# Will this change to a Trainium2 kernel pass its check?

The kernel runs 4 model parts in a row (aimv2, gmlpb, mamba370, rnnt) on the 8 cores of one Trainium2 chip. It is written with Tile and Bass and kept as a source tree under src/, which a build step joins into one file. The check builds it, runs it in the instruction-level simulator with the race detector on, and compares the outputs with a reference. The source before the change passes.

## The change

~~~diff
--- a/src/common/exchange.py
+++ b/src/common/exchange.py
@@ -1,9 +1,28 @@
+from concourse import mybir
+from concourse.replica_groups import get_cc_xor_peer_info
+CORES = [list(range(8))]
+ENGINES = 3 * 16 + 4 * 8
 def send(k, *moves):
-    with k.tc.collective(replica_groups=[list(range(8))], shared_outs=[m[0] for m in moves], sems=len(moves)) as cc:
+    with k.tc.collective(replica_groups=CORES, shared_outs=[m[0] for m in moves], sems=len(moves)) as cc:
         for sem, (out, src, pattern) in zip(cc.sems, moves):
             pattern, *sizes = pattern.split(";")
             how = "rearrange" if "S" in pattern.split("->")[0] else "repeat"
             sizes = {name: int(n) for name, n in (s.split("=") for s in sizes)}
             count = cc.remote_dma_broadcast_einops(out, src, remote_sem=sem, sizes=sizes or None, **{how: pattern})
             cc.wait_inc(sem, count, acquire=[out])
+def to_first(k, *sets):
+    with k.tc.collective(replica_groups=CORES, shared_outs=[s[0] for s in sets], sems=len(sets), stream="outputs", alternate_barrier_sems=True) as cc:
+        for arm in k.tc.SwitchCoreId([mybir.EngineType.Pool], n=128):
+            rank = arm.logical % 8
+            peer = get_cc_xor_peer_info(arm.logical, rank, node_id_4=arm.node_id_4)
+            if rank == 0:
+                cc.wait_entry_barrier(synchronizes=[s[0] for s in sets])
+            for sem, (buffer, parts) in zip(cc.sems, sets):
+                for place, src in parts:
+                    if rank:
+                        cc.remote_dma(place(rank), src, remote_sem=sem, pid=peer.peer_pid, routing_id=peer.peer_routing_id, dma_engine_mask=peer.peer_dma_mask)
+                    else:
+                        k.nc.gpsimd.dma_start(out=place(0), in_=src)
+                if rank == 0:
+                    cc.wait_inc(sem, len(parts) * ENGINES, acquire=[buffer])
 
--- a/src/common/outputs.py
+++ b/src/common/outputs.py
@@ -4,7 +4,7 @@
     return k.tc.If(k.core == 0)
 def gather(k, *sources):
     out = [k.nc.dram_tensor(name, [CORES, *t.shape], BF16) for name, t in sources]
-    exchange.send(k, *[(g[:], t, "R p f -> S R p f") for g, (_, t) in zip(out, sources)])
+    exchange.to_first(k, *[(g[:], [(lambda rank, g=g: g[rank], t)]) for g, (_, t) in zip(out, sources)])
     return out
 def store(k, out, g, rows):
     start = k.nc.sync.dma_start
@@ -15,7 +15,8 @@
             start(out=out[512:768, :].rearrange("(c r) f -> c r f", c=8), in_=g[:, AB:ABC, :])
 def gather_halves(k, y3):
     out = [k.nc.dram_tensor(f"y3_{h}", [CORES, 32, 512], BF16) for h in range(2)]
-    exchange.send(k, *[(g[:], y3[:, h, :], "R (j t) f -> S R t (j f);j=4") for h, g in enumerate(out)])
+    part = lambda g, h, j: (lambda rank: g[rank, :, 128 * j:128 * j + 128], y3[32 * j:32 * j + 32, h, :])
+    exchange.to_first(k, *[(g[:], [part(g, h, j) for j in range(4)]) for h, g in enumerate(out)])
     return out
 def store_halves(k, out, halves):
     with on_first(k):
~~~

## Review

The diff replaces exchange.send with exchange.to_first in gather and gather_halves and opens a collective with stream="outputs". This look asks where src/ calls gather, gather_halves, store, store_halves, collective, SwitchCoreId, and where a stream or alternate_barrier_sems is already named.

~~~text
$ grep -rnE 'gather|store_halves|outputs\.|exchange\.|collective|SwitchCoreId|stream|alternate_barrier|on_first' src
src/main.py:5:from src.common.stream import Stream
src/main.py:25:    k.stream = Stream(k, schedule.LOADS, schedule.SLOT)
src/aimv2/down.py:7:        k.stream.ready(nc.tensor, f"down{n}{f // 8}")
src/aimv2/down.py:20:            k.stream.ready(nc.tensor, f"down{n}{f // 8}")
src/aimv2/down.py:25:            k.stream.release(f"down{n}{j}", k.pe, c)
src/aimv2/project.py:11:            k.stream.ready(nc.tensor, f"wo{h // 4}")
src/aimv2/project.py:21:        k.stream.release(f"wo{j}", pe, c)
src/aimv2/dense.py:19:        k.stream.issue("wpg")
src/aimv2/dense.py:20:        k.stream.take(nc.vector)
src/aimv2/dense.py:29:                k.stream.issue(ISSUE[g])
src/aimv2/attention.py:28:        k.stream.issue("up4")
src/aimv2/attention.py:54:        k.stream.issue("gu5")
src/aimv2/attention.py:75:        k.stream.issue("wzv")
src/aimv2/gate_up.py:20:                k.stream.ready(nc.tensor, name)
src/aimv2/gate_up.py:29:                        k.stream.release(name, pe, c)
src/schedule.py:29:    exchange.send(k, (k["recv1a"][:], k["send1a"][:], turn), (k["recv1b"][:], k["send1b"][:], turn))
src/schedule.py:33:    exchange.send(k, (k["recv2"][:], k["gvn"][:].rearrange("p (s f) -> p s f", s=8), "R t S f -> S t R f"))
src/schedule.py:35:    exchange.send(k, (k["recv3"][:], k["send3"][:], "R f S q t -> S f R q t"))
src/schedule.py:37:    exchange.send(k, (k["recv4"][:], k["send4"][:], "R p q l -> S p R q l"))
src/schedule.py:39:    exchange.send(k, (k["recv5"][:], k["send5"][:], "R p S f l -> S p R f l"))
src/schedule.py:40:    y1, first = outputs.gather(k, ("y1_all", k["y1"][:]), ("y0_first", k["y0_0"][:]))
src/schedule.py:42:    rest, = outputs.gather(k, ("y0_rest", k["y0_1"][:]))
src/schedule.py:43:    outputs.store(k, outs[1], y1, ABC)
src/schedule.py:44:    y2, = outputs.gather(k, ("y2_all", k["y2"][:]))
src/schedule.py:45:    outputs.store(k, outs[0], first, ABC)
src/schedule.py:46:    outputs.store_last(k, outs[0], rest)
src/schedule.py:47:    outputs.store(k, outs[2], y2, AB)
src/schedule.py:48:    outputs.store_halves(k, outs[3], outputs.gather_halves(k, k["y3"]))
src/common/section.py:6:    k.stream.restart()
src/common/outputs.py:3:def on_first(k):
src/common/outputs.py:5:def gather(k, *sources):
src/common/outputs.py:7:    exchange.send(k, *[(g[:], t, "R p f -> S R p f") for g, (_, t) in zip(out, sources)])
src/common/outputs.py:11:    with on_first(k):
src/common/outputs.py:16:def gather_halves(k, y3):
src/common/outputs.py:18:    exchange.send(k, *[(g[:], y3[:, h, :], "R (j t) f -> S R t (j f);j=4") for h, g in enumerate(out)])
src/common/outputs.py:20:def store_halves(k, out, halves):
src/common/outputs.py:21:    with on_first(k):
src/common/outputs.py:26:    with on_first(k):
src/common/exchange.py:2:    with k.tc.collective(replica_groups=[list(range(8))], shared_outs=[m[0] for m in moves], sems=len(moves)) as cc:
src/gmlpb/dense_in.py:28:        k.stream.ready(nc.tensor, name)
(66 lines in all)
~~~

The grep showed the gathers at src/schedule.py:40, 42, 44 and 48, and schedule.py sends before them; no line names stream="outputs" or SwitchCoreId. This look, from that result, asks what order schedule.py gives computation, gathers and stores, and where outs and tiles are set.

~~~text
$ cat -n src/schedule.py | sed -n '1,60p'
1	from src.aimv2 import loads as aimv2_loads
2	from src.aimv2.attention import attention
3	from src.aimv2.dense import dense
4	from src.common import exchange, outputs, vectors
5	from src.common.dims import AB, ABC
6	from src.common.section import section
7	from src.gmlpb import loads as gmlpb_loads
8	from src.gmlpb.dense_out import dense_out
9	from src.gmlpb.spatial import spatial
10	from src.mamba370 import loads as mamba_loads
11	from src.mamba370.sequence import sequence
12	from src.rnnt.last import last
13	from src.rnnt import loads as rnnt_loads
14	LOADS = [*gmlpb_loads.POSITION, *aimv2_loads.FIRST, *mamba_loads.W_IN, *aimv2_loads.DOWN[0], *gmlpb_loads.W_IN, *gmlpb_loads.W_OUT,
15	         *aimv2_loads.DOWN[1], *mamba_loads.W_OUT[0], *rnnt_loads.GATES, *mamba_loads.W_OUT[1], *rnnt_loads.DENSE]
16	SLOT = [*range(14), 1,
17	        0, 2, 3,
18	        4, 5, 6,
19	        7, 8, 9, 10, 11,
20	        12, 13, 1,
21	        0, 2,
22	        7, 8, 9, 10,
23	        11, 3,
24	        7, 8, 0, 2, 11]
25	def run(k):
26	    outs = k.outs
27	    attention(k)
28	    turn = "R e S t -> S e R t"
29	    exchange.send(k, (k["recv1a"][:], k["send1a"][:], turn), (k["recv1b"][:], k["send1b"][:], turn))
30	    with section(k, "vectors"):
31	        vectors.turn(k, k.bank[4:6])
32	    dense(k)
33	    exchange.send(k, (k["recv2"][:], k["gvn"][:].rearrange("p (s f) -> p s f", s=8), "R t S f -> S t R f"))
34	    spatial(k)
35	    exchange.send(k, (k["recv3"][:], k["send3"][:], "R f S q t -> S f R q t"))
36	    dense_out(k)
37	    exchange.send(k, (k["recv4"][:], k["send4"][:], "R p q l -> S p R q l"))
38	    sequence(k)
39	    exchange.send(k, (k["recv5"][:], k["send5"][:], "R p S f l -> S p R f l"))
40	    y1, first = outputs.gather(k, ("y1_all", k["y1"][:]), ("y0_first", k["y0_0"][:]))
41	    last(k)
42	    rest, = outputs.gather(k, ("y0_rest", k["y0_1"][:]))
43	    outputs.store(k, outs[1], y1, ABC)
44	    y2, = outputs.gather(k, ("y2_all", k["y2"][:]))
45	    outputs.store(k, outs[0], first, ABC)
46	    outputs.store_last(k, outs[0], rest)
47	    outputs.store(k, outs[2], y2, AB)
48	    outputs.store_halves(k, outs[3], outputs.gather_halves(k, k["y3"]))
~~~

The last read gave the order: gather y1 and y0_first, last(k), then gathers and stores interleaved at lines 42-48; outs comes from k.outs, and the read did not show where tiles are set. This look, from the names in the diff, asks where lib/ defines the stream, barrier alternation, SwitchCoreId and peer info.

~~~text
$ grep -rnE 'def collective|alternate_barrier_sems|def SwitchCoreId|class SwitchCoreId|def get_cc_xor_peer_info|def wait_entry_barrier|def remote_dma\b|def wait_inc|remote_dma_broadcast_einops\(' lib/concourse
(library or docs, not printed)
~~~

The search pointed to lib/concourse/tile.py: the collective's description near 619, wait_inc at 727, remote_dma at 1108, and wait_entry_barrier at 1200. This look asks what remote_dma checks, orders and counts.

~~~text
$ cat -n lib/concourse/tile.py | sed -n '1108,1187p'
(library or docs, not printed)
~~~

Lines 1108-1139 showed remote_dma asking for the entry barrier wait and, for a send without local_sem, Tile freeing the source on DMA completion; the count per engine was shown only for the fused form. This look, from line 1200 of the same file, asks what wait_entry_barrier refuses, orders and marks as synchronized.

~~~text
$ cat -n lib/concourse/tile.py | sed -n '1200,1279p'
(library or docs, not printed)
~~~

Lines 1200-1209 showed that wait_entry_barrier waits on Pool and is meant for a core whose basic block does not begin with a transfer. The earlier search pointed to line 1917, where, for the signal order key, alternation is tied to stream being None. This look asks what stream="outputs" with alternate_barrier_sems=True gives as a key and barrier set.

~~~text
$ cat -n lib/concourse/tile.py | sed -n '1870,1949p'
(library or docs, not printed)
~~~

Lines 1890-1892 showed that the new key holds two sets of barrier semaphores, and line 1917 concerns the signal order key. The grep pointed at src/common/outputs.py for the readers of the gathered buffers. This look asks which engine stores each gather, under which branch, and which parts it reads.

~~~text
$ cat -n src/common/outputs.py | sed -n '1,32p'
1	from src.common import exchange
2	from src.common.dims import A, AB, ABC, BF16, CORES, D, SEQ
3	def on_first(k):
4	    return k.tc.If(k.core == 0)
5	def gather(k, *sources):
6	    out = [k.nc.dram_tensor(name, [CORES, *t.shape], BF16) for name, t in sources]
7	    exchange.send(k, *[(g[:], t, "R p f -> S R p f") for g, (_, t) in zip(out, sources)])
8	    return out
9	def store(k, out, g, rows):
10	    start = k.nc.sync.dma_start
11	    with on_first(k):
12	        start(out=out[0:480, :].rearrange("(i c j) f -> c i (j f)", c=CORES, j=SEQ), in_=g[:, 0:A, :].rearrange("c (i j) f -> c i (j f)", j=SEQ))
13	        start(out=out[480:512, :].rearrange("(c r) f -> c r f", c=8), in_=g[:, A:AB, :])
14	        if rows == ABC:
15	            start(out=out[512:768, :].rearrange("(c r) f -> c r f", c=8), in_=g[:, AB:ABC, :])
16	def gather_halves(k, y3):
17	    out = [k.nc.dram_tensor(f"y3_{h}", [CORES, 32, 512], BF16) for h in range(2)]
18	    exchange.send(k, *[(g[:], y3[:, h, :], "R (j t) f -> S R t (j f);j=4") for h, g in enumerate(out)])
19	    return out
20	def store_halves(k, out, halves):
21	    with on_first(k):
22	        for h, g in enumerate(halves):
23	            rows = out[240 * h:240 * h + 240, :].rearrange("(i c j) f -> c i (j f)", c=CORES, j=SEQ)
24	            k.nc.sync.dma_start(out=rows, in_=g[:, 0:30, :].rearrange("c (i j) f -> c i (j f)", j=SEQ))
25	def store_last(k, out, g):
26	    with on_first(k):
27	        for n in range(2):
28	            k.nc.sync.dma_start(out=out[768:1280, 512 * n:512 * n + 512].rearrange("(c r) f -> c r f", c=8), in_=g[:, D * n:D * n + D, :])
~~~

outputs.py showed store reading g through nc.sync in on_first's If, rows 0 to A, AB and ABC, and store_halves 30 rows per core. The grep printed k.stream.restart at src/common/section.py:6, which schedule.py uses around vectors. This look asks what a section brackets: engine order, barriers, or tile lifetimes.

~~~text
$ cat -n src/common/section.py | sed -n '1,40p'
1	from contextlib import contextmanager
2	@contextmanager
3	def section(k, name):
4	    for lane in k.lanes:
5	        lane.restart()
6	    k.stream.restart()
7	    k.used, k.early, done = {}, {}, {}
8	    with k.tc.tile_critical(name=name, done=done):
9	        yield
10	        ends = [(lane, lane.n) for lane in k.lanes if lane.n and lane not in k.loose]
11	        for tensor_name, tensor in k.used.items():
12	            for lane, count in k.early.get(tensor_name, ends):
13	                done.setdefault((lane.sem, count), []).append(tensor[:])
14	        for lane in k.lanes:
15	            if lane.n:
16	                done.setdefault((lane.sem, lane.n), [])
17	    k.used = None
18	def finished(k, names, *at):
19	    for n in [names] if isinstance(names, str) else names:
20	        k.early[n] = at
21	def behind(k):
22	    t = k["scrap"]
23	    k.dve(k.nc.vector.memset(t[0:1, 0:1], 0.0))
24	    k.act(k.nc.scalar.copy(t[32:33, 0:1], k["eps"][32:33, :]))
25	    if k.pool.n:
26	        k.pool.hold(k.nc.gpsimd)
27	        k.pool(k.nc.gpsimd.memset(t[64:65, 0:1], 0.0))
~~~

section.py:8-20 showed that tile_critical publishes each used tensor as done at lane counts, with finished() able to name earlier ones. Those lines concern the diff's sources y1, y0_0, y0_1, y2 and y3. This look asks where src/ allocates, writes and finishes them, and what uses their memory afterward.

~~~text
$ grep -rnE 'y[0-3](_[01])?"|y3|\.finished\(|finished\(k|Place\(|SIZE|def tile|\.free\(|alloc|ABC =|AB =|A =|dram_tensor|k\.core|\.lanes|loose' src
src/main.py:23:def tile_stack_aimv2_gmlpb_mamba370_rnnt_kernel(tc, ins, outs):
src/aimv2/down.py:13:    c = k.dve(k.nc.vector.tensor_tensor(k["y0_0"][:, cols], bank[0:ABC, :], k["x1_0"][:, cols], ALU.add))
src/aimv2/down.py:14:    finished(k, "y0_0", (k.dve, c))
src/aimv2/down.py:28:    finished(k, "y0_1", (k.dve, k.dve(k.nc.vector.tensor_tensor(k["y0_1"][:], bank[:], k["x1_1"][:], ALU.add))))
src/aimv2/project.py:51:    finished(k, ["xo_0", "xo_1", "gm_0", "gm_1"], (dve, c))
src/aimv2/plan.py:35:    "y0_0": (W + 12352, [ABC, DIM], BF16),
src/aimv2/plan.py:36:    "y0_1": (W + 14400, [128, 512], BF16),
src/aimv2/dense.py:53:        finished(k, "gvn", (k.dve, send))
src/aimv2/dense.py:65:        finished(k, ["wposT", "bank0", "bank1"], turned, (k.pe, last))
src/aimv2/dense.py:66:        finished(k, "bank2", (k.act, done[2]), (k.pe, last))
src/aimv2/attention.py:10:from src.common.lanes import Ring
src/aimv2/attention.py:89:        finished(k, "send1a", (k.dve, placed))
src/aimv2/attention.py:90:        finished(k, "send1b", (k.dve, end))
src/aimv2/attention.py:91:        finished(k, list(vectors.PLAN), (vector_lane, rows))
src/aimv2/attention.py:92:        finished(k, ["xo_0", "xo_1", "gm_0", "gm_1"], (own_lane, own))
src/aimv2/scores.py:3:from src.common.lanes import Ring
src/aimv2/gate_up.py:3:from src.common.lanes import Ring
src/schedule.py:40:    y1, first = outputs.gather(k, ("y1_all", k["y1"][:]), ("y0_first", k["y0_0"][:]))
src/schedule.py:42:    rest, = outputs.gather(k, ("y0_rest", k["y0_1"][:]))
src/schedule.py:44:    y2, = outputs.gather(k, ("y2_all", k["y2"][:]))
src/schedule.py:48:    outputs.store_halves(k, outs[3], outputs.gather_halves(k, k["y3"]))
src/common/section.py:4:    for lane in k.lanes:
src/common/section.py:10:        ends = [(lane, lane.n) for lane in k.lanes if lane.n and lane not in k.loose]
src/common/section.py:14:        for lane in k.lanes:
src/common/section.py:18:def finished(k, names, *at):
src/common/kit.py:3:from src.common.lanes import Lane
src/common/kit.py:24:        self.lanes = [*self.engine_lanes, *self.io]
src/common/kit.py:25:        self.loose = set(self.io)
src/common/outputs.py:4:    return k.tc.If(k.core == 0)
src/common/outputs.py:6:    out = [k.nc.dram_tensor(name, [CORES, *t.shape], BF16) for name, t in sources]
src/common/outputs.py:16:def gather_halves(k, y3):
src/common/outputs.py:17:    out = [k.nc.dram_tensor(f"y3_{h}", [CORES, 32, 512], BF16) for h in range(2)]
src/common/outputs.py:18:    exchange.send(k, *[(g[:], y3[:, h, :], "R (j t) f -> S R t (j f);j=4") for h, g in enumerate(out)])
src/common/arena.py:11:EXTRA = RING + SLOT * SLOTS
src/common/arena.py:15:        self.slab = nc.alloc_sbuf_tensor("arena", [128, TOTAL], mybir.dt.uint8)
src/common/arena.py:17:        self.bank = [nc.alloc_psum_tensor(f"bank{b}", [128, 512], F32) for b in range(8)]
src/common/arena.py:19:        return self.nc.alloc_sbuf_tensor_at(name, list(shape), dtype, offset=self.base + offset)
src/common/stream.py:2:from src.common.lanes import Lane
src/common/stream.py:11:        k.lanes += self.lane
src/common/stream.py:12:        k.loose |= set(self.lane)
(65 lines in all)
~~~

The grep showed y0_0 and y0_1 at fixed offsets (src/aimv2/plan.py:35-36) but printed no placement of y1, y2 or y3, so reuse of their memory stays open. The earlier search pointed to tile.py 619. This look asks when one collective's barrier or receive semaphore may meet another's increments.

~~~text
$ cat -n lib/concourse/tile.py | sed -n '606,670p'
(library or docs, not printed)
~~~

The earlier search put wait_inc at tile.py 727. This look asks how a count announced in one core's arm alone is treated there.

~~~text
$ cat -n lib/concourse/tile.py | sed -n '727,806p'
(library or docs, not printed)
~~~

Lines 756-759 showed that arms may announce different totals, with the join padding the others, so the unequal counts are allowed. The diff's ENGINES is 3*16 + 4*8 = 80; the earlier search pointed to lib/concourse/replica_groups.py:551. This look asks how many engines each peer's mask holds.

~~~text
$ cat -n lib/concourse/replica_groups.py | sed -n '535,614p'
(library or docs, not printed)
~~~

Lines 551-565 showed that core_id ^ rank names the group's first core and that the mask comes from get_dma_mask_from_physical; they did not show the engines per mask, so 80 stays open. The placement of y1, y2 and y3, the Pool work in last and k.core are also unread. Does the changed kernel pass with those points weighed as open?

## Verdict

1. The change replaces the broadcast to 8 cores in gather and gather_halves with sends to rank 0; rank 0 copies its own part. Before, exchange.send used the returned count and acquire=[out].
2. Stores (outputs.py:9-28) read g on nc.sync under k.core == 0. The new acquire=[buffer] covers remote arrivals; tile.py:756-759 pads the other arms at the join. Ordering of the local copy likely rests on Tile's ordinary tracking, unread.
3. Barrier increments: only rank 0 receives, so a sender may run ahead. For collectives without an entry on the same groups, stream and flag, tile.py:611-623 and 1892 give one token and, with the flag set, two sets in turn; a ready signal first lets land what has by then been announced on its own slots and on those of the previous collective with its token (on trn2 also on some earlier ones), settled ones aside. Every arm waits: the first transfer takes it (1136), rank 0 explicitly (1200-1209). The barrier's own steps were not read.
4. Layout: y3[32j:32j+32, h] goes to columns 128j of g[rank], matching "(j t) f -> t (j f)" with j=4; y3's allocation was not read.
5. Sources: without local_sem Tile tracks the sends' reads (tile.py:1121-1123); section.py:8-16 publishes writers. Later reuse of the bytes is open.
6. The weightiest risk is 3*16 + 4*8 = 80. Too high would likely deadlock, too low would likely race. replica_groups.py:576 gives 0xFFFF, 16 bits, for the HBM peer; 16 engines for the other same-die peers and 8 across D2D are likely but unread. Open, weighed as correct: passes.

Forecast: passes.

## The check

~~~text
tile_stack_aimv2_gmlpb_mamba370_rnnt.py: 50 modules, 1946 lines
Relative error of output 0 in the simulator: 3.386e-03
Relative error of output 1 in the simulator: 5.304e-03
Relative error of output 2 in the simulator: 7.124e-03
Relative error of output 3 in the simulator: 8.391e-03
1 passed
~~~

## What the pass rests on

The check showed that the changed kernel passes, with all four outputs within tolerance. Because seven of the cores receive nothing, the alternation of barrier sets is a candidate for what safety rests on. This look, from bass.py:1303 in the earlier search, asks where lib/ decides whether one barrier set would suffice.

~~~text
$ grep -rnE 'SETS_IN_TURN|alternate_barrier_sems|signal again|barrier.*(one round|twice|run ahead|runs ahead)' lib/concourse
(library or docs, not printed)
~~~

The engines per mask stayed open at the verdict, and ENGINES in the diff sums them for the seven senders; each wait's count is len(parts) * ENGINES. This look asks where lib/concourse/replica_groups.py sets the D2D mask and which branch of get_dma_mask_from_physical gives 16 or fewer engines.

~~~text
$ grep -rnE 'def get_dma_mask_from_physical|def dma_engine_bitmask|D2D|0xFFFF|0x[0-9A-Fa-f]{4}|crosses_d2d' lib/concourse/replica_groups.py
(library or docs, not printed)
~~~

The two searches pointed to bass.py:1768 and to the description of alternate_barrier_sems at tile.py:2363, and showed no line in replica_groups.py that gives a D2D engine count, so that count is not shown. This look, at tile.py:2338-2417 from that result, asks when one set of barrier semaphores is said not to be enough.

~~~text
$ cat -n lib/concourse/tile.py | sed -n '2338,2417p'
(library or docs, not printed)
~~~

Lines 2363-2369 showed that alternation is meant for bodies whose transfers leave some cores of a replica group untied to one another, and that it keeps a signal from counting for the barrier just before its own; the sets change at trace time, so a rolled loop's body or a tc.If arm needs an even number of such collectives. In to_first only rank 0 receives, so this case applies. This run asks whether one barrier set in stream outputs still passes.

The two barrier sets in turn guard the entry barrier. In to_first only rank 0 receives, so a sender that has passed one barrier waits for no other sender and can signal the next. With one set, that signal can be counted by a slower core still waiting at the previous barrier, in place of another core's signal. The wait could then be met by different increments. The race detector should likely report a SemaphoreRace on a barrier semaphore of stream outputs.

~~~diff
--- a/src/common/exchange.py
+++ b/src/common/exchange.py
@@ -11,7 +11,7 @@
             count = cc.remote_dma_broadcast_einops(out, src, remote_sem=sem, sizes=sizes or None, **{how: pattern})
             cc.wait_inc(sem, count, acquire=[out])
 def to_first(k, *sets):
-    with k.tc.collective(replica_groups=CORES, shared_outs=[s[0] for s in sets], sems=len(sets), stream="outputs", alternate_barrier_sems=True) as cc:
+    with k.tc.collective(replica_groups=CORES, shared_outs=[s[0] for s in sets], sems=len(sets), stream="outputs") as cc:
         for arm in k.tc.SwitchCoreId([mybir.EngineType.Pool], n=128):
             rank = arm.logical % 8
             peer = get_cc_xor_peer_info(arm.logical, rank, node_id_4=arm.node_id_4)
~~~

The kernel should build, and the run likely ends in a SemaphoreRace on an entry barrier semaphore, where a core's next ready signal can meet a wait of the previous barrier.

~~~text
tile_stack_aimv2_gmlpb_mamba370_rnnt.py: 50 modules, 1946 lines
E   concourse.bass_interp.WorkerRaceCondition: Worker process crashed during simulation: 1 (exit code 1), 2 (exit code 1), 3 (exit code 1), 4 (exit code 1), 5 (exit code 1), 6 (exit code 1), 7 (exit code 1), 8 (exit code 1)
E   Worker 1 raised bass_rust.SemaphoreRace: core 5 (I-4446) increments semaphore 254:monotonic_254 from 16 to 18 and is ordered neither after Pool (I-2756)'s wait for it >= 16 nor after core 0 (I-2745) (incremented it to 2), core 1 (I-2745) (incremented it to 4), core 6 (I-2745) (incremented it to 6), core 2 (I-2745) (incremented it to 8), core 5 (I-2745) (incremented it to 10), core 4 (I-2745) (incremented it to 12), core 3 (I-2745) (incremented it to 14), core 7 (I-2745) (incremented it to 16), which that wait counted: on hardware it may land first and be what that wait saw instead.
E   (The other workers' errors are in this exception's `raised`, and on stderr.)
1 failed
~~~

## Why

In `to_first` (src/common/exchange.py) seven cores send and only rank 0 receives, so no arrival at a sender holds back its next ready signal until every other core has passed the previous entry barrier. With `alternate_barrier_sems=True` the changed kernel passed. With that argument alone removed, worker 1 raised a SemaphoreRace on monotonic_254: by the message, core 5's increment from 16 to 18 was ordered neither after a Pool wait for at least 16 nor after the eight listed increments, one per core, which that wait counted. The runs do not isolate the count of 80 per part, rank 0's explicit entry wait or the local copy.

In these runs, one barrier set held where `exchange.send` broadcast to all 8 cores and each announced its arrivals; where rank 0 alone received, one set in stream "outputs" failed and two in turn held.

Read before the verdict: src/schedule.py:1-60, lib/concourse/tile.py:1108-1187, lib/concourse/tile.py:1200-1279, lib/concourse/tile.py:1870-1949, src/common/outputs.py:1-32, src/common/section.py:1-40, lib/concourse/tile.py:606-670, lib/concourse/tile.py:727-806, lib/concourse/replica_groups.py:535-614.
